# Will this change to a Trainium2 kernel pass its check?

The kernel runs 3 model parts in a row (qformer, siglip, santa) on the 8 cores of one Trainium2 chip. It is written with Tile and Bass and kept as a source tree under src/, which a build step joins into one file. The check builds it, runs it in the instruction-level simulator with the race detector on, and compares the outputs with a reference. The source before the change passes.

## The change

~~~diff
--- a/src/common/arena.py
+++ b/src/common/arena.py
@@ -22,10 +22,11 @@
             self.at[name] = (offset, size)
             offset += size
         self.size = offset
+        self.ping = nc.alloc_sbuf_tensor_at("ping", [16, 8, 16], BF16, offset=self.base + offset)
         self.banks = [nc.alloc_psum_tensor(f"bank{i}", [128, 512], F32) for i in range(8)]
     @staticmethod
     def total():
-        return sum(ZONES.values())
+        return sum(ZONES.values()) + 256
     def place(self, name, zone, at, shape, dtype=BF16):
         start, size = self.at[zone]
         need = mybir.dt.size(dtype)
--- a/src/common/exchange.py
+++ b/src/common/exchange.py
@@ -7,6 +7,11 @@
     def __init__(self, kit, posts):
         self.kit, self.posts = kit, posts
         shared = [ap for aps in posts.values() for ap in aps]
+        tags = [k for k in posts if k in ("parts", "mix3", "parts3", "xn0")]
+        self.ping_to = kit.arena.ping
+        for tag in tags:
+            posts = {**posts, **{f"p{tag}{r}": [] for r in range(8)}}
+        shared = shared + [self.ping_to[:, :, :]]
         self.context = kit.tc.collective(replica_groups=GROUP, shared_outs=shared, sems=len(posts))
         self.cc = self.context.__enter__()
         self.slots = dict(zip(posts, self.cc.sems, strict=True))
@@ -15,6 +20,8 @@
         for kind, dst, src, pattern, sizes in sends:
             form = {kind: pattern, "sizes": sizes}
             total += self.cc.remote_dma_broadcast_einops(dst, src, remote_sem=self.slots[name], **form)
+        if name in ("parts", "mix3", "parts3", "xn0"):
+            self.ping("p" + name, self.ping_to, sends[0][2].tensor[0:16, 0:16] if name != "mix3" else sends[0][2].tensor[0:16, 0, 0:16])
         self.cc.wait_inc(self.slots[name], total, acquire=list(self.posts[name]))
     def swap(self, name, sends):
         for arm in self.kit.tc.SwitchCoreId([mybir.EngineType.Pool], n=NODE):
@@ -33,6 +40,14 @@
             arrivals = [(len(sends(o // 2)), self.route(o, rank)["dma_engine_mask"]) for o in range(rank % 2, CORES, 2)]
             total = sum(n * bin(mask).count("1") for n, mask in arrivals)
             self.cc.wait_inc(slot, total, acquire=list(self.posts[name]))
+    def ping(self, tag, dst, src):
+        for arm in self.kit.tc.SwitchCoreId([mybir.EngineType.Pool], n=NODE):
+            rank = arm.logical % CORES
+            self.cc.remote_dma(dst[:, rank, :], src, remote_sem=self.slots[f"{tag}{rank}"], **self.route(arm.logical, arm.logical - rank))
+            if rank == 0:
+                for r in range(CORES):
+                    n = bin(self.route(r, 0)["dma_engine_mask"]).count("1")
+                    self.cc.wait_inc(self.slots[f"{tag}{r}"], n, acquire=[dst[:, :, :]], block_collective=True)
     def to_first(self, name, sends):
         slot = self.slots[name]
         masks = {rank: self.route(rank, 0)["dma_engine_mask"] for rank in range(CORES)}
~~~

## Review

The diff adds a ping inside the broadcast method of src/common/exchange.py, between issuing the sends and the wait on their semaphore. This look reads the file from the first hunk on: what do route, swap, to_first and the end of the collective do with semaphores and with the Pool queue?

~~~text
$ cat -n src/common/exchange.py | sed -n '1,75p'
1	from concourse import mybir
2	from concourse.libnrt import PhysicalAddress, get_dma_mask_from_physical, logical_to_physical_core_id
3	from src.common.mesh import CORES
4	GROUP = [list(range(CORES))]
5	NODE = 128
6	class Exchange:
7	    def __init__(self, kit, posts):
8	        self.kit, self.posts = kit, posts
9	        shared = [ap for aps in posts.values() for ap in aps]
10	        self.context = kit.tc.collective(replica_groups=GROUP, shared_outs=shared, sems=len(posts))
11	        self.cc = self.context.__enter__()
12	        self.slots = dict(zip(posts, self.cc.sems, strict=True))
13	    def post(self, name, sends):
14	        total = 0
15	        for kind, dst, src, pattern, sizes in sends:
16	            form = {kind: pattern, "sizes": sizes}
17	            total += self.cc.remote_dma_broadcast_einops(dst, src, remote_sem=self.slots[name], **form)
18	        self.cc.wait_inc(self.slots[name], total, acquire=list(self.posts[name]))
19	    def swap(self, name, sends):
20	        for arm in self.kit.tc.SwitchCoreId([mybir.EngineType.Pool], n=NODE):
21	            route = self.route(arm.logical, arm.logical ^ 1)
22	            for dst, src in sends:
23	                self.cc.remote_dma(dst, src, remote_sem=self.slots[name], **route)
24	            total = len(sends) * bin(route["dma_engine_mask"]).count("1")
25	        self.cc.wait_inc(self.slots[name], total, acquire=list(self.posts[name]))
26	    def to_half(self, name, sends):
27	        slot = self.slots[name]
28	        for arm in self.kit.tc.SwitchCoreId([mybir.EngineType.Pool], n=NODE):
29	            rank = arm.logical % CORES
30	            for other in range(rank % 2, CORES, 2):
31	                for dst, src in sends(rank // 2):
32	                    self.cc.remote_dma(dst, src, remote_sem=slot, **self.route(arm.logical, arm.logical - rank + other))
33	            arrivals = [(len(sends(o // 2)), self.route(o, rank)["dma_engine_mask"]) for o in range(rank % 2, CORES, 2)]
34	            total = sum(n * bin(mask).count("1") for n, mask in arrivals)
35	            self.cc.wait_inc(slot, total, acquire=list(self.posts[name]))
36	    def to_first(self, name, sends):
37	        slot = self.slots[name]
38	        masks = {rank: self.route(rank, 0)["dma_engine_mask"] for rank in range(CORES)}
39	        for arm in self.kit.tc.SwitchCoreId([mybir.EngineType.Pool], n=NODE):
40	            rank = arm.logical % CORES
41	            for dst, src in sends(rank):
42	                self.cc.remote_dma(dst, src, remote_sem=slot, **self.route(arm.logical, arm.logical - rank))
43	            if rank == 0:
44	                total = sum(len(sends(r)) * bin(masks[r]).count("1") for r in range(CORES))
45	                self.cc.wait_inc(slot, total, acquire=list(self.posts[name]))
46	    @staticmethod
47	    def route(here, there):
48	        source, target = logical_to_physical_core_id(here), logical_to_physical_core_id(there)
49	        address = PhysicalAddress.from_phys(target)
50	        mask = get_dma_mask_from_physical(source, target)
51	        return {"pid": address.pnc, "routing_id": address.rid, "dma_engine_mask": mask}
52	    def close(self):
53	        self.context.__exit__(None, None, None)
54	def gather(dst, src, pattern, **sizes):
55	    return "repeat", dst, src, pattern, sizes
56	def scatter(dst, src, pattern, **sizes):
57	    return "rearrange", dst, src, pattern, sizes
~~~

The file showed that to_half and to_first call wait_inc inside a SwitchCoreId arm on Pool, route gives the mask, and close only exits the context. From the diff's tag list: where in src/ are the exchanges constructed and the names parts, mix3, parts3 and xn0 posted, and with which sources?

~~~text
$ grep -rnE 'Exchange\(|\.post\(|\.swap\(|to_half\(|to_first\(|"parts"|"mix3"|"parts3"|"xn0"|exchange\.close|\.close\(|Arena\(|Arena\.total|\.total\(|\.banks|arena\.base|self\.base|SwitchCoreId' src
src/schedule.py:24:    with tc.nc.sbuf_tensor("slab", [128, Arena.total()], mybir.dt.uint8):
src/schedule.py:25:        kit = Kit(tc, ins, outs, tc.nc.sbuf_base - Arena.total())
src/schedule.py:33:        wires = Exchange(kit, one.posts())
src/schedule.py:42:        wires.close()
src/schedule.py:43:        wires = Exchange(kit, two.posts(one))
src/schedule.py:49:        wires.close()
src/schedule.py:50:        wires = Exchange(kit, three.posts(two))
src/schedule.py:57:        wires.close()
src/common/kit.py:14:        self.arena = Arena(nc, slab)
src/common/arena.py:19:        self.nc, self.base, self.at = nc, slab, {}
src/common/arena.py:25:        self.banks = [nc.alloc_psum_tensor(f"bank{i}", [128, 512], F32) for i in range(8)]
src/common/arena.py:35:        return self.nc.alloc_sbuf_tensor_at(name, list(shape), dtype, offset=self.base + start + at)
src/common/arena.py:46:        return self.banks[bank][:, :]
src/common/arena.py:48:        return self.banks[bank][:, :].bitcast(BF16)
src/common/order.py:42:        self.keep(marks, *(self.kit.arena.banks[k] for k in numbers))
src/common/vectors.py:32:        s.banks([done], bank)
src/common/exchange.py:20:        for arm in self.kit.tc.SwitchCoreId([mybir.EngineType.Pool], n=NODE):
src/common/exchange.py:26:    def to_half(self, name, sends):
src/common/exchange.py:28:        for arm in self.kit.tc.SwitchCoreId([mybir.EngineType.Pool], n=NODE):
src/common/exchange.py:36:    def to_first(self, name, sends):
src/common/exchange.py:39:        for arm in self.kit.tc.SwitchCoreId([mybir.EngineType.Pool], n=NODE):
src/qformer/layer.py:30:            s.banks([mark], bank)
src/qformer/layer.py:33:        s.banks([mixed[0]], 6)
src/qformer/layer.py:34:        s.banks([mixed[1]], 1)
src/qformer/layer.py:38:    wires.post("mix1", [gather(plan.all1_a[:, :, :], plan.mix1_a[:, :], ROWS), gather(plan.all1_b[:, :, :], plan.mix1_b[:, :], ROWS)])
src/qformer/layer.py:45:        s.banks([a], 2)
src/qformer/layer.py:46:        s.banks([b], 7)
src/qformer/layer.py:48:    wires.swap("keys", source.key_swap(plan))
src/qformer/layer.py:56:        s.banks([done], *rows)
src/qformer/layer.py:68:        s.banks(out[:1], 4)
src/qformer/layer.py:69:        s.banks(out[1:], 5)
src/qformer/layer.py:71:        s.banks([normed[2]], 6)
src/qformer/layer.py:72:        s.banks([normed[5]], 3)
src/qformer/layer.py:73:        s.banks([normed[2], normed[5]], 0, 1)
src/qformer/layer.py:76:    wires.swap("values", source.value_swap(plan))
src/qformer/layer.py:77:def to_half(plan):
src/qformer/layer.py:100:        s.banks([mixed[0]], 5)
src/qformer/layer.py:101:        s.banks([mixed[1]], 6)
src/qformer/layer.py:102:        s.banks([exps[2][1]], 0, 1, 7)
src/qformer/layer.py:103:        s.banks([turned[1]], 2, 3)
(79 lines in all)
~~~

The grep showed three Exchange contexts, at src/schedule.py lines 33, 43 and 50, with closes at 42, 49 and 57; the list was cut, so the posts of the four tags did not appear. This look reads that file: what runs between each construction and close, and what slab does the base come from?

~~~text
$ cat -n src/schedule.py | sed -n '1,60p'
1	from concourse import mybir
2	from concourse.bass import ds
3	from src.common.arena import Arena
4	from src.common.consts import Consts
5	from src.common.exchange import Exchange
6	from src.common.kit import Kit
7	from src.common.order import section
8	from src.common.stream import Stream, small
9	from src.qformer import layer as qformer
10	from src.qformer.loads import early_vectors, middle_vectors
11	from src.qformer.loads import late_vectors as qformer_vectors
12	from src.qformer.loads import source as qformer_source
13	from src.qformer.plan import Plan as QformerPlan
14	from src.santa import layer as santa
15	from src.santa.loads import late_vectors as santa_vectors
16	from src.santa.loads import source as santa_source
17	from src.santa.plan import Plan as SantaPlan
18	from src.santa.plan import constants as santa_constants
19	from src.siglip import layer as siglip
20	from src.siglip.loads import late_vectors as siglip_vectors
21	from src.siglip.loads import source as siglip_source
22	from src.siglip.plan import Plan as SiglipPlan
23	def run(tc, ins, outs):
24	    with tc.nc.sbuf_tensor("slab", [128, Arena.total()], mybir.dt.uint8):
25	        kit = Kit(tc, ins, outs, tc.nc.sbuf_base - Arena.total())
26	        kit.consts = Consts(kit)
27	        one = QformerPlan(kit)
28	        two = SiglipPlan(kit, one.end)
29	        three = SantaPlan(kit, two.end, two.pack)
30	        vectors = [*qformer_vectors(kit, one, two.pack), *siglip_vectors(kit, two), *santa_vectors(kit, three)]
31	        loads = [*qformer_source(kit, one), ("vec2", None, vectors), *siglip_source(kit, two), *santa_source(kit, three)]
32	        stream = Stream(kit, loads)
33	        wires = Exchange(kit, one.posts())
34	        start(kit, one, two, three)
35	        stream.batch("w_o")
36	        qformer.self_attention(kit, one, wires)
37	        qformer.source_keys(kit, one, wires)
38	        qformer.first_close(kit, one, wires, stream)
39	        qformer.cross_attention(kit, one, wires)
40	        qformer.feed_forward(kit, one, wires, stream, two.pack)
41	        qformer.hand_over(kit, one, wires, stream)
42	        wires.close()
43	        wires = Exchange(kit, two.posts(one))
44	        qformer.rows_out(kit, one, wires)
45	        siglip.attend(kit, two, wires, stream, one.all_xn0)
46	        qformer.output(kit, one)
47	        siglip.feed_forward(kit, two, wires, stream, one.all_y0)
48	        siglip.hand_over(kit, two, wires, three)
49	        wires.close()
50	        wires = Exchange(kit, three.posts(two))
51	        siglip.rows_out(kit, two, wires)
52	        santa.columns(kit, three, wires, two.all_xn3)
53	        gate = santa.attend(kit, three, wires)
54	        stream.pause(gate)
55	        siglip.output(kit, two)
56	        santa.finish(kit, three, wires, two.x2_cols)
57	        wires.close()
58	        santa.output(kit, three)
59	def start(kit, one, two, three):
60	    with section(kit, "start") as s:
~~~

The same cut list left open which layer posts the tags parts, mix3, parts3 and xn0 named in the diff. This look greps those names alone: in which files and lines are they posted and listed in posts, and from what source tiles?

~~~text
$ grep -rnE '"parts"|"mix3"|"parts3"|"xn0"|def posts|wires\.to_first|wires\.post|parts=|mix3=|parts3=|xn0=' src
src/common/vectors.py:33:    def col(self, vector, k=0, parts=slice(0, 128)):
src/qformer/layer.py:38:    wires.post("mix1", [gather(plan.all1_a[:, :, :], plan.mix1_a[:, :], ROWS), gather(plan.all1_b[:, :, :], plan.mix1_b[:, :], ROWS)])
src/qformer/layer.py:138:    wires.post("parts", [scatter(plan.parts[:, :], plan.part[:, :], "R (S r) n -> S (R r) n")])
src/qformer/layer.py:153:    wires.post("xn0", [gather(plan.all_xn0[:, :, :], plan.xn0[:, :], "R (t r) n -> S (R r) t n", t=2)])
src/qformer/layer.py:155:    wires.post("y0", [gather(plan.all_y0[:, :, :], plan.y0[:, :], "R (t r) n -> S (R r) t n", t=2)])
src/qformer/plan.py:75:                "parts": bf(128, c.DIM),
src/qformer/plan.py:76:                "xn0": bf(32, c.DIM),
src/qformer/plan.py:84:    def posts(self):
src/qformer/plan.py:90:            "parts": [self.parts[:, :]],
src/qformer/plan.py:91:            "xn0": [self.all_xn0[:, :, :]],
src/santa/layer.py:20:    wires.post("qkv", [scatter(plan.received[:, :, :], plan.sent[:, :], "R (S b) n -> S b R n")])
src/santa/layer.py:35:    wires.post("mix", [gather(plan.all_mix[:, :, :], plan.mix[:, :], ROWS)])
src/santa/layer.py:45:    wires.to_first("y2", lambda rank: [(plan.all_y2[:, rank, :], plan.y2[:, :])])
src/santa/plan.py:33:    def posts(self, before):
src/siglip/layer.py:27:    wires.post("mix3", [scatter(plan.all_a[:, :, :], plan.mix_a[:, :, :], "R p S n -> S p R n"), *thin])
src/siglip/layer.py:56:    wires.post("parts3", [scatter(plan.parts[:, :], plan.part[:, :], "R (S r) n -> S (R r) n")])
src/siglip/layer.py:72:    wires.post("xn3", [gather(plan.all_xn3[:, :], plan.xn3[:, :], "R r n -> S (R r) n")])
src/siglip/layer.py:73:    wires.post("cols3", [scatter(plan.x2_cols[:, :], plan.y1_wide[:, :], "R r (S n) -> S (R r) n")])
src/siglip/layer.py:75:    wires.post("y1", [gather(plan.all_y1[:, :, :, :], plan.y1[:, :], "R (t r) n -> S t R r n", t=2)])
src/siglip/plan.py:42:    def posts(self, before):
src/siglip/plan.py:45:            "mix3": [self.all_a[:, :, :], self.all_b[:, :]],
src/siglip/plan.py:46:            "parts3": [self.parts[:, :]],
~~~

The posts of parts and xn0 stand at src/qformer/layer.py lines 138 and 153, and mix3 and parts3 at src/siglip/layer.py lines 27 and 56; each dict comes from a posts method in a plan. Hazard one: the ping sources are read late. This look reads around 138 and 153: what writes part and xn0, and what overwrites them after?

~~~text
$ cat -n src/qformer/layer.py | sed -n '105,170p'
105	        s.rest(plan.x1T, plan.w_cq, plan.cq_a, plan.cq_b, plan.ck_a, plan.ck_b, plan.cv, plan.cp, plan.cpT)
106	        s.rest(plan.b_cq, plan.b_cv, plan.norm_c, plan.norm_c16, *plan.soft.tensors, kit.consts.eye, kit.consts.zeros, kit.consts.spill)
107	    wires.to_half("mix2", to_half(plan))
108	def feed_forward(kit, plan, wires, stream, pack):
109	    consts = kit.consts
110	    with section(kit, "feed_forward") as s:
111	        rows = (0, 1)
112	        close.residual(s, plan, rows, plan.b_co, turned=plan.x1T)
113	        pack.turn(s, 2)
114	        sums, banks = (4, 7), (5, 6, 0, 1, 2, 3)
115	        mlp.start(s, plan, sums)
116	        warm(s, 12, 3)
117	        projected = close.project(s, plan, rows, plan.mixT2, plan.w_co)
118	        gate = s.gate(projected[0])
119	        normed = close.norm(s, plan, rows, (2, 3), projected, plan.x2T, plan.norm_c, lambda: warm(s, 14, 5))
120	        hid = [mlp.up(s, plan, pack, 0, banks[0], normed), mlp.up(s, plan, pack, 1, banks[1])]
121	        mlp.residual(s, plan, sums)
122	        for m in range(2, 6):
123	            hid.append(mlp.up(s, plan, pack, m, banks[m]))
124	            mlp.down(s, plan, m - 2, sums, hid[m - 2])
125	        mlp.down(s, plan, 4, sums, hid[4])
126	        summed = mlp.down(s, plan, 5, sums, hid[5])
127	        preload(s, kit.ACT.Exp)
128	        out = mlp.finish(s, plan, sums, summed)
129	        s.keep(out, plan.part)
130	        s.banks([out[0]], 4)
131	        s.banks([out[1]], 7)
132	        s.banks([hid[5]], 5, 6, 0, 1, 3)
133	        s.rest(plan.x1T, plan.x2T, plan.mixT2, plan.xn, plan.w_co, plan.w_up, plan.w_down, plan.hid)
134	        s.rest(plan.b_co, plan.b_down, pack.cols, plan.norm_c, *plan.stats.tensors, *consts.close, *consts.quarter)
135	        s.rest(consts.zeros, consts.spill)
136	        s.banks([hid[5]], 2)
137	    stream.batch("w_down a of siglip", gate)
138	    wires.post("parts", [scatter(plan.parts[:, :], plan.part[:, :], "R (S r) n -> S (R r) n")])
139	def hand_over(kit, plan, wires, stream):
140	    consts = kit.consts
141	    with section(kit, "fold") as s:
142	        warm(s, 10, 0)
143	        summed, rows = fold.rows(s, plan, (5, 6))
144	        gate = s.gate(summed)
145	        warm(s, 20, 1)
146	        done = fold.hand_over(s, plan, after.EPS, rows)
147	        s.keep(rows, plan.y0)
148	        s.keep([done], plan.xn0)
149	        s.banks([done], 0, 1, 5, 6)
150	        s.rest(plan.parts, plan.rows, plan.y0, plan.g_m, plan.b_m, *plan.stats.tensors[:4])
151	        s.rest(consts.fold, consts.power, consts.zeros)
152	    stream.batch("w_down b of siglip", gate)
153	    wires.post("xn0", [gather(plan.all_xn0[:, :, :], plan.xn0[:, :], "R (t r) n -> S (R r) t n", t=2)])
154	def rows_out(kit, plan, wires):
155	    wires.post("y0", [gather(plan.all_y0[:, :, :], plan.y0[:, :], "R (t r) n -> S (R r) t n", t=2)])
156	def output(kit, plan):
157	    rows = kit.outs[0][:, :].rearrange("(t p) n -> p t n", t=2)
158	    kit.sp.dma_start(rows, plan.all_y0[:, :, :])
~~~

The same grep named posts at line 84 of src/qformer/plan.py, with entries for parts and xn0. This look reads that method and the placements before it: which tags stand in one.posts, and at what zones and offsets do part, xn0 and their receivers lie?

~~~text
$ cat -n src/qformer/plan.py | sed -n '40,100p'
40	            },
41	        ).values()
42	        self.w_up, self.w_down = lay("a3", {"w_up": bf(128, c.TILES, c.HIDDEN), "w_down": bf(128, c.TILES, c.DIM)}).values()
43	        self.ck_a, self.ck_b, self.cv = lay(
44	            "kv", {"ck_a": bf(128, 2, c.OWN), "ck_b": bf(64, 2, c.OWN), "cv": bf(128, 8, c.COLS)}
45	        ).values()
46	        self.w_cq, self.mixT, self.xn, self.x1T, self.x2T, self.hid, self.cq_a, self.cq_b = lay(
47	            "row",
48	            {
49	                "w_cq": bf(128, c.TILES, c.COLS),
50	                "mixT": bf(128, c.TILES, c.HALF),
51	                "xn": bf(128, c.DIM),
52	                "x1T": bf(128, c.TILES, c.HALF),
53	                "x2T": bf(128, c.TILES, c.HALF),
54	                "hid": bf(128, c.TILES, c.HALF),
55	                "cq_a": bf(128, c.HALF),
56	                "cq_b": bf(64, c.HALF),
57	            },
58	        ).values()
59	        (self.rows,) = lay("act", {"rows0": ([32, c.DIM], F32)}, at=12288).values()
60	        self.wire(kit)
61	        self.vectors(kit)
62	    def wire(self, kit):
63	        bf = lambda *shape: (list(shape), BF16)
64	        placed = kit.line_up(
65	            "wire",
66	            {
67	                "mix1_a": bf(128, c.HALF),
68	                "mix1_b": bf(64, c.HALF),
69	                "all1_a": bf(128, 8, c.HALF),
70	                "all1_b": bf(64, 8, c.HALF),
71	                "mix2_a": bf(128, c.HALF),
72	                "mix2_b": bf(64, c.HALF),
73	                "mixT2": bf(128, c.TILES, c.HALF),
74	                "part": bf(128, c.DIM),
75	                "parts": bf(128, c.DIM),
76	                "xn0": bf(32, c.DIM),
77	                "all_xn0": bf(128, 2, c.DIM),
78	                "y0": bf(32, c.DIM),
79	                "all_y0": bf(128, 2, c.DIM),
80	            },
81	        )
82	        for name, tensor in placed.items():
83	            setattr(self, name, tensor)
84	    def posts(self):
85	        return {
86	            "keys": [self.ck_a[:, 1, :], self.ck_b[:, 1, :]],
87	            "values": [self.cv[:, 4:8, :]],
88	            "mix1": [self.all1_a[:, :, :], self.all1_b[:, :, :]],
89	            "mix2": [self.mixT2[:, :, :]],
90	            "parts": [self.parts[:, :]],
91	            "xn0": [self.all_xn0[:, :, :]],
92	        }
93	    def vectors(self, kit):
94	        row = lambda n: ([1, n], BF16)
95	        items = {name: row(c.COLS) for name in ("b_q", "b_k")}
96	        items |= dict.fromkeys(("b_v", "b_cq", "b_ck", "b_cv"), ([128, 2], BF16))
97	        items |= {name: row(c.DIM) for name in ("b_o", "b_co", "b_down")}
98	        items |= dict.fromkeys(("norm_a16", "norm_c16"), ([128, 2, c.TILES], BF16))
99	        items |= dict.fromkeys(("norm_a", "norm_c"), ([128, 2, c.TILES], F32))
100	        items |= dict.fromkeys(("g_m", "b_m"), ([32, c.DIM], BF16))
~~~

The grep also named posts at line 42 of src/siglip/plan.py, with mix3 and parts3. This look reads it: which tags stand in two.posts, does xn0 come back in through the argument before, and where do mix_a and part lie?

~~~text
$ cat -n src/siglip/plan.py | sed -n '1,60p'
1	from src.common.arena import BF16, F32
2	from src.common.norm import Stats
3	from src.common.softmax import Soft
4	from src.common.vectors import Pack
5	from src.siglip import config as c
6	class Plan:
7	    def __init__(self, kit, vec_at):
8	        bf = lambda *shape: (list(shape), BF16)
9	        lay = kit.line_up
10	        for name, tensor in {
11	            **lay("a4", {f"w_{n}": bf(128, c.TILES, c.COLS) for n in "qkv"}),
12	            **lay("a2", {"s_w_o": bf(128, c.TILES, c.DIM)}),
13	            **lay("a1", {"s_w_up": bf(128, c.TILES, c.HIDDEN)}),
14	            **lay("a0", {"s_w_down": bf(128, c.HIDDEN_TILES, c.DIM)}),
15	            **lay(
16	                "act",
17	                {
18	                    "hT": bf(128, c.TILES, c.POSITIONS),
19	                    "s_q": bf(c.HEAD, c.HEADS, c.POSITIONS),
20	                    "s_k": bf(c.HEAD, c.HEADS, c.POSITIONS),
21	                    "s_v": bf(128, 2, c.COLS + 24),
22	                    "s_p": bf(128, 4, c.POSITIONS),
23	                    "s_pT": bf(128, c.HEADS, 2, c.POSITIONS),
24	                },
25	            ),
26	            **lay("kv", {"s_xn": bf(128, c.DIM), "hmT": bf(128, c.TILES, c.HALF), "s_hid": bf(128, c.HIDDEN_TILES, c.HALF)}),
27	            **lay("row", {"x": bf(128, c.ONCE), "x1": bf(128, c.DIM)}),
28	            **lay("wire", {"s_mix_a": bf(128, 8, c.HALF), "s_mix_b": bf(64, 8, c.HALF), "s_all_a": bf(128, 8, c.HALF),
29	                           "s_all_b": bf(128, c.HALF), "s_part": bf(128, c.DIM), "s_parts": bf(128, c.DIM)}, at=20352),
30	            **lay("wire", {"xn3": bf(16, c.DIM), "all_xn3": bf(128, c.DIM), "x2_cols": bf(128, 256),
31	                           "y1_wide": bf(16, 2048), "y1": bf(32, c.DIM)}),
32	        }.items():
33	            setattr(self, name.removeprefix("s_"), tensor)
34	        self.all_y1 = kit.nc.dram_tensor("all_y1", [2, 8, 16, c.DIM], BF16)
35	        self.pack = Pack(kit, "pack", vec_at, c.PACKED)
36	        at = vec_at + Pack.size(sum(c.PACKED.values()))
37	        self.b_o, self.b_down = lay("vec", {"s_b_o": bf(1, c.DIM), "s_b_down": bf(1, c.DIM)}, at).values()
38	        at += 2 * 2 * c.DIM
39	        self.soft = Soft(kit, "ss", "vec", at, 128, 4)
40	        self.stats = Stats(kit, "sn", "vec", at + Soft.size(4), 128, 6)
41	        self.end = at + Soft.size(4) + Stats.size(6)
42	    def posts(self, before):
43	        return {
44	            "y0": [before.all_y0[:, :, :]],
45	            "mix3": [self.all_a[:, :, :], self.all_b[:, :]],
46	            "parts3": [self.parts[:, :]],
47	            "xn3": [self.all_xn3[:, :]],
48	            "cols3": [self.x2_cols[:, :]],
49	        }
~~~

part and xn0 stand at distinct places of one wire line_up; contexts one and two each hold two tags. Hazards named: reuse of ping by two pings in one context without a return; exhaustion or reuse of semaphores; slab size; a wait in the rank 0 arm that blocks. Which library lines define block_collective, wait_inc and the collective?

~~~text
$ grep -rnE 'block_collective|def wait_inc|def collective|def remote_dma\b|def remote_dma\(|class .*Collective' lib/concourse
(library or docs, not printed)
~~~

The grep pointed to lib/concourse/tile.py line 603 for TileCollectiveContext and line 727 for wait_inc, and lib/concourse/open_sends.py line 656 for a message on executed waits. This look reads the context's rules around line 655: what must precede a repeated send into the same shared place, and what holds the next context?

~~~text
$ cat -n lib/concourse/tile.py | sed -n '603,682p'
(library or docs, not printed)
~~~

From the same grep, wait_inc begins at lib/concourse/tile.py line 727 and uses block_collective at lines 771 to 806. This look reads it: does an executed wait in the rank 0 arm hold later sends of that core, does it move the other cores, and can it block the queue?

~~~text
$ cat -n lib/concourse/tile.py | sed -n '727,806p'
(library or docs, not printed)
~~~

The lines showed that an executed wait holds this collective's later sends on that core, and that the group deadlocks if one of them is part of what the wait counts or if a peer needs one before it can send what is counted; rank 0 has sent parts before it. Nothing read returns word of that wait to rank r before its xn0 ping. How does the detector treat two remote writes of one place from one queue?

~~~text
$ grep -rnE '(race|Race|unordered|overlap).*(remote|peer|RDMA|same queue|same ring|two writes|write-write|other core)|(remote|RDMA|peer).*(race|unordered|not ordered|FIFO)|ring of [0-9a-z]+ collective|collective semaphores? (ring|per)|(same|one) (queue|ring).*(not order|unordered|any order|in order|FIFO)' docs
(library or docs, not printed)
~~~

docs/trainium-docs/engines/05-dma-engines.md line 425 says of descriptors that share both an SDMA engine and a queue on it that they start in order, but that the completion of a later one does not guarantee that an earlier one has finished writing, so queue order alone does not show the writes of the two pings to be ordered. The earlier grep put remote_dma at lib/concourse/tile.py line 1108: does it make a second send to one destination wait for the first?

~~~text
$ cat -n lib/concourse/tile.py | sed -n '1108,1187p'
(library or docs, not printed)
~~~

The lines of remote_dma showed, for a send without local_sem, an assignment of a DMA-complete semaphore that releases the source, and a call to _touch on the destination; they showed no explicit wait of a second send for the first. Slab size, ring capacity and the body of _touch stay open. Does the check report unordered writes of ping on core 0, or another result?

## Verdict

1. The change adds tile ping, 256 bytes above the zones, and a ping to rank 0 in four posts, with its own slot per tag and rank.
2. Semaphores: separate slots keep the counts of two pings apart. Ring capacity was not read and stays open, as does whether the slab, larger by 256, fits.
3. Deadlock: rank 0 waits on Pool (block_collective). In post its broadcast stands before the wait, and each peer's ping comes right after that peer's own broadcast, so the wait likely ends.
4. Sources: part and xn0 are separate entries of qformer/plan.py lines 74 and 76; without local_sem, a DMA-complete semaphore releases the source of remote_dma. Later writers of the mix3 and parts3 sources were not read and stay open.
5. Contexts: the ready signal waits, among others, for the arrivals announced so far on the slots of the previous collective with its token, unless settled (tile.py lines 611-615), which likely separates the pings of successive contexts.
6. Within one context, parts (layer.py line 138) and xn0 (line 153) both write ping[:, r, :] on rank 0; mix3 and parts3 do likewise. Rank r needs rank 0's parts, sent before rank 0's wait, and no message read after that wait reaches rank r before its xn0 ping. Queue order does not make the first write complete. A wait of the second send on the first's completion was not seen in the lines of remote_dma, though _touch was not opened.
7. Step 6 weighs most: likely two unordered writes, a data race.

Forecast: data race.

## The check

~~~text
tile_stack_qformer_siglip_santa.py: 38 modules, 1741 lines
E   concourse.bass_interp.WorkerRaceCondition: Worker process crashed during simulation: 1 (exit code 1)
E   Worker 1 raised bass_rust.RaceCondition: Multi-core race on timed_kernel/ping_94: prior op issued by core 2, current op issued by core 2 (detected on core 0)
E   WRITE(timed_kernel/ping_94) without proper synchronization with prior op WRITE(timed_kernel/ping_94) that updates collective_8_88 to 16, but this WRITE only waited on collective_8_88 >= 0.
E   Prior Instruction I-2651 :  PL RemoteDMAHostgenTriggerAnt wait:S[monotonic_255]>=R[Pool_monotonic_255_cnt] out=[dt.bfloat16@timed_kernel/ping_94_set+32:[[128, 16], [1, 16]]] in=[dt.bfloat16@timed_kernel/part_150_set:[[768, 16], [1, 16]]] local_sem_update=SyncUpdate(sync_type='semaphore', id=138, ant_name='DMAHOSTGEN3_88', update_mode='sem-add-imm', update_value=16, update_reg=None) dma_engine_masks=[65535] alu_ops=[0] n_srcs=[1] n_dsts=[1] dst_core_ids=[4] dst_routing_ids=[0] dst_write_sems=[121] dst_write_sem_names=['collective_8_88'] src_core_ids=[256] src_read_sems=[256] src_read_sem_names=['']  layer=timed_kernel
E   Current Instruction I-2988 :  PL RemoteDMAHostgenTriggerAnt wait:S[monotonic_255]>=R[Pool_monotonic_255_cnt] out=[dt.bfloat16@timed_kernel/ping_94_set+32:[[128, 16], [1, 16]]] in=[dt.bfloat16@timed_kernel/xn0_152_set:[[768, 16], [1, 16]]] local_sem_update=SyncUpdate(sync_type='semaphore', id=136, ant_name='DMAHOSTGEN1_88', update_mode='sem-add-imm', update_value=16, update_reg=None) dma_engine_masks=[65535] alu_ops=[0] n_srcs=[1] n_dsts=[1] dst_core_ids=[4] dst_routing_ids=[0] dst_write_sems=[129] dst_write_sem_names=['collective_16_88'] src_core_ids=[256] src_read_sems=[256] src_read_sem_names=['']  layer=timed_kernel
E   Prior WRITE AP: PhysicalAccessPattern(ap=[[128, 16], [1, 16]], offset=32, dtype=dt.bfloat16, dynamic_ap_info=None, memref='timed_kernel/ping_94', memsetref='timed_kernel/ping_94_set', shape_register=None, bass_ap=None)
E   Current WRITE AP: PhysicalAccessPattern(ap=[[128, 16], [1, 16]], offset=32, dtype=dt.bfloat16, dynamic_ap_info=None, memref='timed_kernel/ping_94', memsetref='timed_kernel/ping_94_set', shape_register=None, bass_ap=None)
E   Shadow view of prior WRITE:794
E   Shadow view of current WRITE:794
E   Prior Instruction Traceback:
E     File "test_sim_stack_qformer_siglip_santa.py", line 1161, in test_tile_stack_qformer_siglip_santa
E       _rtest()
E     File "test_sim_stack_qformer_siglip_santa.py", line 867, in test_tile_stack_qformer_siglip_santa
E       _ret = tile_stack_qformer_siglip_santa_kernel(tc, ins, outs)
E     File "src/main.py:6, in tile_stack_qformer_siglip_santa_kernel
E       schedule__run(tc, ins, outs)
E     File "src/schedule.py:40, in schedule__run
E       qformer_layer__feed_forward(kit, one, wires, stream, two.pack)
E     File "src/qformer/layer.py:138, in qformer_layer__feed_forward
E       wires.post("parts", [common_exchange__scatter(plan.parts[:, :], plan.part[:, :], "R (S r) n -> S (R r) n")])
E     File "src/common/exchange.py:24, in post
E       self.ping("p" + name, self.ping_to, sends[0][2].tensor[0:16, 0:16] if name != "mix3" else sends[0][2].tensor[0:16, 0, 0:16])
E     File "src/common/exchange.py:46, in ping
E       self.cc.remote_dma(dst[:, rank, :], src, remote_sem=self.slots[f"{tag}{rank}"], **self.route(arm.logical, arm.logical - rank))
E     File "concourse/tile.py", line 1128, in remote_dma
E   Current Instruction Traceback:
E     File "test_sim_stack_qformer_siglip_santa.py", line 1161, in test_tile_stack_qformer_siglip_santa
E       _rtest()
E     File "test_sim_stack_qformer_siglip_santa.py", line 867, in test_tile_stack_qformer_siglip_santa
E       _ret = tile_stack_qformer_siglip_santa_kernel(tc, ins, outs)
E     File "src/main.py:6, in tile_stack_qformer_siglip_santa_kernel
E       schedule__run(tc, ins, outs)
E     File "src/schedule.py:41, in schedule__run
E       qformer_layer__hand_over(kit, one, wires, stream)
E     File "src/qformer/layer.py:153, in qformer_layer__hand_over
E       wires.post("xn0", [common_exchange__gather(plan.all_xn0[:, :, :], plan.xn0[:, :], "R (t r) n -> S (R r) t n", t=2)])
E     File "src/common/exchange.py:24, in post
E       self.ping("p" + name, self.ping_to, sends[0][2].tensor[0:16, 0:16] if name != "mix3" else sends[0][2].tensor[0:16, 0, 0:16])
E     File "src/common/exchange.py:46, in ping
E       self.cc.remote_dma(dst[:, rank, :], src, remote_sem=self.slots[f"{tag}{rank}"], **self.route(arm.logical, arm.logical - rank))
E     File "concourse/tile.py", line 1128, in remote_dma
1 failed
~~~

## Finding the cause

The check answered: two writes of ping by core 2, I-2651 from layer.py:138 and I-2988 from layer.py:153, lack an order on core 0. The diff places ping in src/common/arena.py. How large are the zones, how is the tail of the slab allotted, and is there room for one place per tag?

~~~text
$ cat -n src/common/arena.py | sed -n '1,50p'
1	from concourse import mybir
2	BF16, F32 = mybir.dt.bfloat16, mybir.dt.float32
3	ZONES = {
4	    "const": 5120,
5	    "vec": 23552,
6	    "act": 21760,
7	    "a0": 22528,
8	    "a1": 22528,
9	    "a2": 26880,
10	    "a3": 18432,
11	    "a4": 9216,
12	    "kv": 7168,
13	    "row": 11264,
14	    "wire": 33792,
15	    "out": 4096,
16	}
17	class Arena:
18	    def __init__(self, nc, slab):
19	        self.nc, self.base, self.at = nc, slab, {}
20	        offset = 0
21	        for name, size in ZONES.items():
22	            self.at[name] = (offset, size)
23	            offset += size
24	        self.size = offset
25	        self.ping = nc.alloc_sbuf_tensor_at("ping", [16, 8, 16], BF16, offset=self.base + offset)
26	        self.banks = [nc.alloc_psum_tensor(f"bank{i}", [128, 512], F32) for i in range(8)]
27	    @staticmethod
28	    def total():
29	        return sum(ZONES.values()) + 256
30	    def place(self, name, zone, at, shape, dtype=BF16):
31	        start, size = self.at[zone]
32	        need = mybir.dt.size(dtype)
33	        for n in shape[1:]:
34	            need *= n
35	        assert at % 32 == 0 and at + need <= size, (name, zone, at, need, size)
36	        return self.nc.alloc_sbuf_tensor_at(name, list(shape), dtype, offset=self.base + start + at)
37	    def line_up(self, zone, items, at=0):
38	        placed = {}
39	        for name, (shape, dtype) in items.items():
40	            placed[name] = self.place(name, zone, at, shape, dtype)
41	            need = mybir.dt.size(dtype)
42	            for n in shape[1:]:
43	                need *= n
44	            at += (need + 31) // 32 * 32
45	        return placed
46	    def f32(self, bank):
47	        return self.banks[bank][:, :]
48	    def bf16(self, bank):
49	        return self.banks[bank][:, :].bitcast(BF16)
~~~

The check's message puts the writes in ping of src/common/exchange.py, called from line 24 for both tags. This look reads the changed file: what are the exact lines of the constructor, of the call in post and of ping, so that each tag can have its own destination?

~~~text
$ cat -n src/common/exchange.py | sed -n '1,60p'
1	from concourse import mybir
2	from concourse.libnrt import PhysicalAddress, get_dma_mask_from_physical, logical_to_physical_core_id
3	from src.common.mesh import CORES
4	GROUP = [list(range(CORES))]
5	NODE = 128
6	class Exchange:
7	    def __init__(self, kit, posts):
8	        self.kit, self.posts = kit, posts
9	        shared = [ap for aps in posts.values() for ap in aps]
10	        tags = [k for k in posts if k in ("parts", "mix3", "parts3", "xn0")]
11	        self.ping_to = kit.arena.ping
12	        for tag in tags:
13	            posts = {**posts, **{f"p{tag}{r}": [] for r in range(8)}}
14	        shared = shared + [self.ping_to[:, :, :]]
15	        self.context = kit.tc.collective(replica_groups=GROUP, shared_outs=shared, sems=len(posts))
16	        self.cc = self.context.__enter__()
17	        self.slots = dict(zip(posts, self.cc.sems, strict=True))
18	    def post(self, name, sends):
19	        total = 0
20	        for kind, dst, src, pattern, sizes in sends:
21	            form = {kind: pattern, "sizes": sizes}
22	            total += self.cc.remote_dma_broadcast_einops(dst, src, remote_sem=self.slots[name], **form)
23	        if name in ("parts", "mix3", "parts3", "xn0"):
24	            self.ping("p" + name, self.ping_to, sends[0][2].tensor[0:16, 0:16] if name != "mix3" else sends[0][2].tensor[0:16, 0, 0:16])
25	        self.cc.wait_inc(self.slots[name], total, acquire=list(self.posts[name]))
26	    def swap(self, name, sends):
27	        for arm in self.kit.tc.SwitchCoreId([mybir.EngineType.Pool], n=NODE):
28	            route = self.route(arm.logical, arm.logical ^ 1)
29	            for dst, src in sends:
30	                self.cc.remote_dma(dst, src, remote_sem=self.slots[name], **route)
31	            total = len(sends) * bin(route["dma_engine_mask"]).count("1")
32	        self.cc.wait_inc(self.slots[name], total, acquire=list(self.posts[name]))
33	    def to_half(self, name, sends):
34	        slot = self.slots[name]
35	        for arm in self.kit.tc.SwitchCoreId([mybir.EngineType.Pool], n=NODE):
36	            rank = arm.logical % CORES
37	            for other in range(rank % 2, CORES, 2):
38	                for dst, src in sends(rank // 2):
39	                    self.cc.remote_dma(dst, src, remote_sem=slot, **self.route(arm.logical, arm.logical - rank + other))
40	            arrivals = [(len(sends(o // 2)), self.route(o, rank)["dma_engine_mask"]) for o in range(rank % 2, CORES, 2)]
41	            total = sum(n * bin(mask).count("1") for n, mask in arrivals)
42	            self.cc.wait_inc(slot, total, acquire=list(self.posts[name]))
43	    def ping(self, tag, dst, src):
44	        for arm in self.kit.tc.SwitchCoreId([mybir.EngineType.Pool], n=NODE):
45	            rank = arm.logical % CORES
46	            self.cc.remote_dma(dst[:, rank, :], src, remote_sem=self.slots[f"{tag}{rank}"], **self.route(arm.logical, arm.logical - rank))
47	            if rank == 0:
48	                for r in range(CORES):
49	                    n = bin(self.route(r, 0)["dma_engine_mask"]).count("1")
50	                    self.cc.wait_inc(self.slots[f"{tag}{r}"], n, acquire=[dst[:, :, :]], block_collective=True)
51	    def to_first(self, name, sends):
52	        slot = self.slots[name]
53	        masks = {rank: self.route(rank, 0)["dma_engine_mask"] for rank in range(CORES)}
54	        for arm in self.kit.tc.SwitchCoreId([mybir.EngineType.Pool], n=NODE):
55	            rank = arm.logical % CORES
56	            for dst, src in sends(rank):
57	                self.cc.remote_dma(dst, src, remote_sem=slot, **self.route(arm.logical, arm.logical - rank))
58	            if rank == 0:
59	                total = sum(len(sends(r)) * bin(masks[r]).count("1") for r in range(CORES))
60	                self.cc.wait_inc(slot, total, acquire=list(self.posts[name]))
~~~

The size of SBUF per partition decides whether a larger ping fits beside the zones. Which lines of the library state the SBUF size or the refusal of an allocation that exceeds it?

~~~text
$ grep -rnE '(SBUF|sbuf)_?(SIZE|size|BYTES|bytes|limit|LIMIT|capacity|top|end)[A-Za-z_]* *[:=]|sbuf_base *=|Not enough (SBUF|space)' lib/concourse
(library or docs, not printed)
~~~

The zones sum to 206336 bytes by the listed sizes, and ping adds 256 while using 16 partitions; other partitions of those bytes can hold one place per tag. The size grep gave no limit, so that question stays open. Does an access pattern accept a further index?

~~~text
$ grep -rnE 'def __getitem__|^class (AP|SBTensorHandle|TensorHandle)|def alloc_sbuf_tensor_at' lib/concourse/bass_core_rust.pyi
(library or docs, not printed)
~~~

The question of the index form also has a second source: the same names in lib/concourse/bass.py, where alloc_sbuf_tensor_at and the access pattern may be defined. Does any line there show an index on an access pattern?

~~~text
$ grep -rnE 'def __getitem__|^class AP|def alloc_sbuf_tensor_at|AP = ' lib/concourse/bass.py
(nothing)
~~~

No line was shown for indexing an access pattern, so that question stays open and the patch indexes the tensor itself, as dst[...] already does. Each tag gets its own 16 partitions of ping in the same 256 bytes. Does the check pass once the two pings of a context no longer share a place?

The message names I-2651 (layer.py:138, parts) and I-2988 (layer.py:153, xn0), both sent by core 2 to ping at element offset 32 on core 0. The change gives each tag and rank its own semaphore, but in exchange.py lines 24 and 46 every tag uses the one place dst[:, rank, :]. Core 0 waits for the first ping in line 50, yet core 2 sends its xn0 ping without a message from core 0 that follows that wait: rank 0's parts broadcast precedes it. The race detector reports that the second write waited only for collective_8_88 >= 0 while the first brings it to 16. The cure is a separate 16-partition block of ping per tag, which needs no additional bytes per partition.

~~~diff
--- a/src/common/arena.py
+++ b/src/common/arena.py
@@ -22,7 +22,7 @@
             self.at[name] = (offset, size)
             offset += size
         self.size = offset
-        self.ping = nc.alloc_sbuf_tensor_at("ping", [16, 8, 16], BF16, offset=self.base + offset)
+        self.ping = nc.alloc_sbuf_tensor_at("ping", [64, 8, 16], BF16, offset=self.base + offset)
         self.banks = [nc.alloc_psum_tensor(f"bank{i}", [128, 512], F32) for i in range(8)]
     @staticmethod
     def total():
--- a/src/common/exchange.py
+++ b/src/common/exchange.py
@@ -41,13 +41,14 @@
             total = sum(n * bin(mask).count("1") for n, mask in arrivals)
             self.cc.wait_inc(slot, total, acquire=list(self.posts[name]))
     def ping(self, tag, dst, src):
+        at = 16 * ("pparts", "pmix3", "pparts3", "pxn0").index(tag)
         for arm in self.kit.tc.SwitchCoreId([mybir.EngineType.Pool], n=NODE):
             rank = arm.logical % CORES
-            self.cc.remote_dma(dst[:, rank, :], src, remote_sem=self.slots[f"{tag}{rank}"], **self.route(arm.logical, arm.logical - rank))
+            self.cc.remote_dma(dst[at : at + 16, rank, :], src, remote_sem=self.slots[f"{tag}{rank}"], **self.route(arm.logical, arm.logical - rank))
             if rank == 0:
                 for r in range(CORES):
                     n = bin(self.route(r, 0)["dma_engine_mask"]).count("1")
-                    self.cc.wait_inc(self.slots[f"{tag}{r}"], n, acquire=[dst[:, :, :]], block_collective=True)
+                    self.cc.wait_inc(self.slots[f"{tag}{r}"], n, acquire=[dst[at : at + 16, r, :]], block_collective=True)
     def to_first(self, name, sends):
         slot = self.slots[name]
         masks = {rank: self.route(rank, 0)["dma_engine_mask"] for rank in range(CORES)}
~~~

The check likely passes: the pings of parts, mix3, parts3 and xn0 write disjoint blocks of ping, so the reported pair of writes no longer overlaps. The remaining risk is a further hazard that the first race hid, such as a reused ping source, which was not read.

~~~text
tile_stack_qformer_siglip_santa.py: 38 modules, 1742 lines
Relative error of output 0 in the simulator: 4.840e-03
Relative error of output 1 in the simulator: 5.903e-03
Relative error of output 2 in the simulator: 6.651e-03
1 passed
~~~

The fix was run again with one part left out at a time (lines of the changed kernel):
- src/common/arena.py:25: needed; without it: E   IndexError: slice (Some(48), Some(64), None) for dimension 0 is out of range [0, 16] for [16, 8, 16]
- src/common/exchange.py:44: needed; without it: E   NameError: name 'at' is not defined
- src/common/exchange.py:46: needed; without it: E   AssertionError: remote DMA transfer[0] dst covers 2048 bytes but src covers 512; every operand of a transfer must cover the same bytes (an SBUF operand counts every partition it covers)
- src/common/exchange.py:50: not needed, the check passes without it.

What is left of the fix, which passes:

~~~diff
--- a/src/common/arena.py
+++ b/src/common/arena.py
@@ -22,7 +22,7 @@
             self.at[name] = (offset, size)
             offset += size
         self.size = offset
-        self.ping = nc.alloc_sbuf_tensor_at("ping", [16, 8, 16], BF16, offset=self.base + offset)
+        self.ping = nc.alloc_sbuf_tensor_at("ping", [64, 8, 16], BF16, offset=self.base + offset)
         self.banks = [nc.alloc_psum_tensor(f"bank{i}", [128, 512], F32) for i in range(8)]
     @staticmethod
     def total():
--- a/src/common/exchange.py
+++ b/src/common/exchange.py
@@ -41,9 +41,10 @@
             total = sum(n * bin(mask).count("1") for n, mask in arrivals)
             self.cc.wait_inc(slot, total, acquire=list(self.posts[name]))
     def ping(self, tag, dst, src):
+        at = 16 * ("pparts", "pmix3", "pparts3", "pxn0").index(tag)
         for arm in self.kit.tc.SwitchCoreId([mybir.EngineType.Pool], n=NODE):
             rank = arm.logical % CORES
-            self.cc.remote_dma(dst[:, rank, :], src, remote_sem=self.slots[f"{tag}{rank}"], **self.route(arm.logical, arm.logical - rank))
+            self.cc.remote_dma(dst[at : at + 16, rank, :], src, remote_sem=self.slots[f"{tag}{rank}"], **self.route(arm.logical, arm.logical - rank))
             if rank == 0:
                 for r in range(CORES):
                     n = bin(self.route(r, 0)["dma_engine_mask"]).count("1")
~~~

## Why

In src/common/exchange.py every tag's ping writes ping[:, rank, :] on core 0. Core 2 sent the pings of "parts" (src/qformer/layer.py:138) and "xn0" (line 153) to the same bytes, each with its own semaphore. The detector raised RaceCondition: the second write had waited only for collective_8_88 >= 0, while the first raises it to 16. Core 0's executed wait follows its own "parts" broadcast, and no post between lines 138 and 153 tells core 2 that this wait has ended. With a 16-partition block of ping per tag the check passed. No run tried a message back, and none shows whether "mix3" and "parts3" would have raced too. In these runs two pings from one core into the same bytes, with no message back between them, failed, and pings into separate blocks held.

Read before the verdict: src/common/exchange.py:1-75, src/schedule.py:1-60, src/qformer/layer.py:105-170, src/qformer/plan.py:40-100, src/siglip/plan.py:1-60, lib/concourse/tile.py:603-682, lib/concourse/tile.py:727-806, lib/concourse/tile.py:1108-1187.
